# Will this change to a Trainium2 kernel pass its check?

The kernel runs 3 model parts in a row (fastc, vitl, phimoe) on the 8 cores of one Trainium2 chip. It is written with Tile and Bass and kept as a source tree under src/, which a build step joins into one file. The check builds it, runs it in the instruction-level simulator with the race detector on, and compares the outputs with a reference. The source before the change passes.

## The change

~~~diff
--- a/src/schedule.py
+++ b/src/schedule.py
@@ -72,7 +72,8 @@
     with opened(m, [h.shares[:, :, :]], 1) as cc:
         last_mlp(m, v, h, own)
         cc.send(shares_to_all(h))
-    stream.start(16, 17, 18, behind=(h.shares,))
+    stream.start(17, behind=(h.last_got,))
+    stream.start(16, 18, behind=(h.shares,))
     return own
 def phimoe(m, v, h, own):
     y1, y2 = [(t[:, :, :], t[:, 0, :]) for t in v.y1_all], (h.y2_all[:, :, :], h.y2_all[:, 0, :])
~~~

## Review

The diff moves stream number 17 in src/schedule.py from waiting behind h.shares to waiting behind h.last_got. Question: what surrounds the hunk in src/schedule.py, and which calls precede stream.start?

~~~text
$ cat -n src/schedule.py | sed -n '1,80p'
1	from src.common.exchange import in_written_order, on_core_0, opened
2	from src.common.names import BF16, SP
3	from src.common.stream import Stream
4	from src.fastc import attend as fc_attend
5	from src.fastc.conv import conv
6	from src.fastc.config import EPS
7	from src.fastc.ffn import ffn, then_norm
8	from src.fastc.final import rows_plan, second_group, store_rows, then_out, to_next, turn_out
9	from src.fastc.qkv import queries_keys, to_heads, values, values_to_heads
10	from src.fastc.start import Meanwhile, load_small, other_diagonals, start
11	from src.fastc.state import Fastc
12	from src.phimoe import attend as ph_attend
13	from src.phimoe.leave import collect, leave, mix_to_all
14	from src.phimoe.prepare import prepare, turn_keys
15	from src.phimoe.rows import shares_to_all
16	from src.phimoe.state import Phimoe
17	from src.vitl import attend as vl_attend
18	from src.vitl.config import PIECES
19	from src.vitl.enter import enter
20	from src.vitl.fold import Fold, fold_bias_now
21	from src.vitl.last import last_mlp
22	from src.vitl.mlp import Own, rest
23	from src.vitl.project import last_to_all, project, turn_bias
24	from src.vitl.state import Vitl
25	def fastc(m, f, v, h, stream):
26	    start(m, f, stream)
27	    ffn(m, f, f.xin, "f1", f.f1up, f.f1down, Meanwhile(m, f), then_norm(m, f, EPS), 3)
28	    with opened(m, [f.qT[0:64, :], f.kT[0:64, :]], 2) as cc:
29	        queries_keys(m, f)
30	        cc.send(*to_heads(f))
31	    with opened(m, [f.V[:, :, 0:64]], 3, "values") as cc:
32	        values(m, f)
33	        cc.send(*values_to_heads(f))
34	    other_diagonals(m, f)
35	    stream.start(3, 4, 5, 6, behind=(f.kT, f.V))
36	    with opened(m, [f.mix_got[0:84, :, :]], 1) as cc:
37	        fc_attend.attend(m, f)
38	        cc.send(fc_attend.to_owners(f))
39	    stream.start(8, 9, behind=(f.mix_got,))
40	    load_small(m, f, v, h)
41	    with opened(m, [c[:, :, :, :] for c in v.c_all], 2) as cc:
42	        conv(m, f)
43	        stream.start(10, 11)
44	        ffn(m, f, f.x, "f2", f.f2up, f.f2down, Fold(m, v), then_out(m, f), 5)
45	        turn_out(m, f, 0)
46	        cc.send(to_next(f, v, 0))
47	        second_group(m, f)
48	        fold_bias_now(m, v)
49	        turn_keys(m, h, (0, 1))
50	        turn_out(m, f, 1)
51	        cc.send(to_next(f, v, 1))
52	def vitl(m, f, v, h, stream, y0_all):
53	    turn_bias(m, v)
54	    enter(m, v)
55	    stream.start(12, behind=v.c_all)
56	    plan, outs = rows_plan(f, v, y0_all)
57	    with opened(m, outs, 2, "aside") as cc:
58	        cc.point_to_point(m, plan, outs)
59	    stream.start(7, 13, 14)
60	    v.load_late(m, h)
61	    with opened(m, [v.mix_got[:, :, :]], 1) as cc:
62	        vl_attend.attend(m, v)
63	        cc.send(vl_attend.to_owners(v))
64	    store_rows(m, f, y0_all)
65	    prepare(m, h)
66	    turn_keys(m, h, (2, 3))
67	    stream.start(15, behind=(v.mix_got,))
68	    own = Own(m, v)
69	    with opened(m, [h.last_got[:, :, :]], 1, "last") as cc:
70	        project(m, v, h, own)
71	        last_to_all(m, h, cc)
72	    with opened(m, [h.shares[:, :, :]], 1) as cc:
73	        last_mlp(m, v, h, own)
74	        cc.send(shares_to_all(h))
75	    stream.start(16, 17, 18, behind=(h.shares,))
76	    return own
77	def phimoe(m, v, h, own):
78	    y1, y2 = [(t[:, :, :], t[:, 0, :]) for t in v.y1_all], (h.y2_all[:, :, :], h.y2_all[:, 0, :])
79	    with opened(m, [out for out, _ in y1[:2]], 2, "aside") as cc:
80	        ph_attend.attend(m, h, own)
~~~

The lines showed that 17 started after 16 behind h.shares, received at line 74, while h.last_got is received at line 71. Question, from the import at line 3: what does Stream.start do with its numbers and behind, and which engine and semaphores does each load use?

~~~text
$ cat -n src/common/stream.py | sed -n '1,80p'
1	from src.common.engines import section, whole
2	from src.common.memory import RING, RING_AT, SLOT
3	from src.common.names import BF16
4	def hold(m, tensors):
5	    if tensors:
6	        m.nc.sync.keepalive_nop([m.nc.sync.lower_ap(whole(t)) for t in tensors])
7	class Batch:
8	    def __init__(self, m, done, name):
9	        self.done, self.sem, self.count, self.tensors = done, m.tc.alloc_semaphore("in_" + name), 0, []
10	    def load(self, queue, tensor, *moves):
11	        for out, src in moves:
12	            queue.dma_start(out=out, in_=src).then_inc(self.sem, 16)
13	        self.count += 16 * len(moves)
14	        self.tensors.append(tensor)
15	    def end(self):
16	        self.done.more[(self.sem, self.count)] = self.tensors
17	class Stream:
18	    def __init__(self, m):
19	        self.m, self.loads, self.sems = m, {}, {}
20	    def add(self, name, slot, inner, src, group=None):
21	        t = self.place(name, slot, inner, src.shape[0] // 128, src.shape[1])
22	        self.load(name, slot, t, [(t[:, :, :], src.rearrange("(k p) n -> p k n", p=128))], group)
23	        return t
24	    def place(self, name, slot, inner, k, n):
25	        return self.m.arena.on(name, [128, k, n], BF16, RING_AT + (slot % RING) * SLOT + inner)
26	    def add_at(self, name, slot, offset, src, group=None):
27	        t = self.m.arena.on(name, [128, src.shape[0] // 128, src.shape[1]], BF16, offset)
28	        self.load(name, slot, t, [(t[:, :, :], src.rearrange("(k p) n -> p k n", p=128))], group)
29	        return t
30	    def load(self, name, slot, tensor, moves, group=None):
31	        self.loads.setdefault(slot, []).append((group or name, tensor, moves))
32	    def start(self, *slots, behind=()):
33	        with section(self.m, "load") as done:
34	            hold(self.m, behind)
35	            self.emit(done, *slots)
36	            next(iter(done.more.values())).extend(behind)
37	    def emit(self, done, *slots, first=None):
38	        for s in slots:
39	            groups = {}
40	            for group, tensor, moves in self.loads.pop(s):
41	                groups.setdefault(group, []).append((tensor, moves))
42	            for n, (group, loads) in enumerate(groups.items()):
43	                if first is not None and n >= first:
44	                    self.loads.setdefault(s, []).extend((group, *load) for load in loads)
45	                    continue
46	                sem, count = self.sem(s, group), 0
47	                for tensor, moves in loads:
48	                    for out, src in moves:
49	                        self.m.nc.sync.dma_start(out=out, in_=src).then_inc(sem, 16)
50	                        count += 16
51	                done.more[(sem, count)] = [tensor for tensor, _ in loads]
52	    def sem(self, slot, group):
53	        place, groups = slot % RING, self.sems.setdefault(slot % RING, {})
54	        names = groups.setdefault(slot, [])
55	        if group not in names:
56	            names.append(group)
57	        n = names.index(group)
58	        if (place, n) not in self.sems:
59	            self.sems[place, n] = self.m.tc.alloc_semaphore(f"in_{place}_{n}")
60	        return self.sems[place, n]
~~~

Stream.start opens a load section on sync, holds there on the behind tensors, then issues DMAs whose semaphore comes from slot modulo RING and the group's index; place takes the address from slot modulo RING too, while add_at takes a given offset. Questions: which tensors load as which slots, what are last_got and shares, and what are RING, RING_AT and SLOT?

~~~text
$ grep -rnE 'last_got|\.shares|RING|\.add\(|\.add_at\(|stream\.(place|load|emit)' src
src/vitl/last.py:12:                last = nc.tensor.matmul(ps[j], lhsT=v.up[0][:, k, 128 * j : 128 * j + 128], rhs=h.last_got[:, k, :], start=k == 0, stop=k == 7)
src/vitl/last.py:16:        done.at(pe.now(), h.last_got, v.up[0])
src/vitl/project.py:60:    cc.from_core(m, 7, h.last_got[:, :, :], h.last_send[:, :, :])
src/vitl/state.py:6:from src.common.memory import RING_AT, SLOT
src/vitl/state.py:36:        self.y1_all = [m.arena.on(f"vl_y1_all{i}", [128, 8, width], BF16, RING_AT + 2 * SLOT + 16 * first) for i, (first, width, _) in enumerate(PIECES)]
src/vitl/state.py:37:        self.raw, self.folded = (stream.place(n, 6, b, k, width) for n, b, k, width in (("vl_raw", 0, 24, 128), ("vl_folded", 6144, 4, 384)))
src/vitl/state.py:38:        self.low = m.arena.on("vl_low", [128, 384], F32, RING_AT + 6 * SLOT + 9216)
src/vitl/state.py:39:        stream.load("vl_raw", 6, self.raw, [(self.raw[:, 8 * j + 4 * h : 8 * j + 4 * h + 4, :], i["vitl_w_" + k][512 * h : 512 * h + 512, :].rearrange("(p k) n -> p k n", k=4))
src/vitl/state.py:41:        self.wo = stream.add("vl_wo", 7, 0, i["vitl_w_o"])
src/vitl/state.py:43:        self.up = [stream.place(f"vl_up{j}", 8 + j, 0, 8, 1024) for j in range(4)]
src/vitl/state.py:44:        self.down = [stream.place(f"vl_down{j}", 12 + j, 0, 8, 1024) for j in range(3)] + [at("vl_down3", [128, 8, 1024], BF16)]
src/vitl/state.py:47:            stream.load(f"vl_up{j}", 8 + j, self.up[j], [(self.up[j][:, :, 128 * t : 128 * (t + n)], up[:, :, m.ds(u * 512, 128 * n)]) for t, u, n in parts])
src/vitl/state.py:48:            stream.load(f"vl_down{j}", 12 + j, self.down[j], [(self.down[j][:, t : t + n, :], down[:, m.ds(u * 4, n), :]) for t, u, n in parts])
src/schedule.py:69:    with opened(m, [h.last_got[:, :, :]], 1, "last") as cc:
src/schedule.py:72:    with opened(m, [h.shares[:, :, :]], 1) as cc:
src/schedule.py:75:    stream.start(16, 17, 18, behind=(h.shares,))
src/common/arena.py:1:from src.common.memory import FIXED_AT, PLAN, RING_AT, SLAB, SLOT, verify
src/common/arena.py:17:        assert RING_AT <= offset < FIXED_AT + SLOT
src/common/stream.py:2:from src.common.memory import RING, RING_AT, SLOT
src/common/stream.py:25:        return self.m.arena.on(name, [128, k, n], BF16, RING_AT + (slot % RING) * SLOT + inner)
src/common/stream.py:53:        place, groups = slot % RING, self.sems.setdefault(slot % RING, {})
src/common/memory.py:5:RING_AT, SLOT, RING = 61_440, 16_384, 8
src/common/memory.py:6:FIXED_AT = RING_AT + RING * SLOT
src/common/memory.py:110:    "ph_last_got": (28672, "project", "mlp"),
src/common/memory.py:148:        assert hi <= RING_AT or lo >= FIXED_AT + SLOT and hi <= SLAB, name
src/phimoe/rows.py:5:    return to_all(h.shares[:, :, :], h.share[:, :], "R p f -> S p R f")
src/phimoe/rows.py:11:        last = nc.tensor.matmul(y1, lhsT=m.const.ident[:, :], rhs=h.shares[:, r, :], start=r == 0, stop=r == 7)
src/phimoe/state.py:3:from src.common.memory import FIXED_AT, RING_AT, SLOT
src/phimoe/state.py:20:        self.last_got = at("ph_last_got", [128, 8, ROWS], BF16)
src/phimoe/state.py:24:        self.shares = at("ph_shares", [128, 8, 8 * ROWS], BF16)
src/phimoe/state.py:51:        self.wo = stream.add_at("ph_wo", 18, RING_AT + 8192, i["phimoe_w_o"])
src/phimoe/state.py:54:        t = m.arena.on("ph_w" + k, [128, 16, src.shape[1]], BF16, RING_AT + inner)
src/phimoe/state.py:55:        stream.load("ph_w" + k, slot, t, [(t[:, :, :].rearrange("p (c k) n -> p c (k n)", c=2), src.rearrange("(c p k) n -> p c (k n)", p=128, k=8))], "q" if k == "q" else "kv")
src/phimoe/attend.py:66:        done.at(m.pe.now(), m.const.ident, h.shares, h.avg, h.ones, h.diag, h.xT, h.sq, h.hT, h.wq, h.wk, h.wv, h.rot, h.raw, h.qk, h.keys, h.sT, h.ident32,
src/build.py:29:            out.add(n.name)
src/build.py:36:                out.add(n.id)
src/build.py:38:                out.add(n.name)
src/build.py:90:            top and self.strong.add(home)
src/build.py:96:                top and self.strong.add(home)
src/build.py:176:        seen.add(a)
(47 lines in all)
~~~

RING is 8, RING_AT 61440 and SLOT 16384; vl_up0 to vl_up3 lie in places 0 to 3, and the phimoe tensors load in src/phimoe/state.py. Question: at which offset does slot 17 load there, and what do slots 16 and 18 load?

~~~text
$ cat -n src/phimoe/state.py | sed -n '1,66p'
1	from src.common.columns import Columns
2	from src.common.names import BF16, F32
3	from src.common.memory import FIXED_AT, RING_AT, SLOT
4	from src.common.stream import Batch
5	from src.phimoe.config import OWN, ROWS
6	class Phimoe:
7	    def __init__(self, m, stream):
8	        at, i = m.arena.at, m.ins
9	        self.cols = Columns(m, "ph", [], spare=2)
10	        self.gb_rows, self.gb = at("ph_gb_rows", [4, 1024], BF16), at("ph_gb", [128, 8, 4], F32)
11	        self.own_rows = at("ph_own_rows", [128, 32], BF16)
12	        self.ident32 = at("ident32", [128, 128], F32)
13	        self.mask = at("ph_mask", [64, OWN], F32)
14	        self.tiles16 = at("ph_tiles16", [OWN, 4, OWN], BF16)
15	        self.rot = at("ph_rot", [128, 128], BF16)
16	        self.keys, self.values = (m.arena.on("ph_" + n, [128, OWN, 2, 128], BF16, FIXED_AT + b) for n, b in (("keys", 0), ("values", 8192)))
17	        self.flag = at("ph_flag", [128, 1], F32)
18	        self.avg = at("ph_avg", [128, 128], BF16)
19	        self.last_send = at("ph_last_send", [128, 8, ROWS], BF16)
20	        self.last_got = at("ph_last_got", [128, 8, ROWS], BF16)
21	        self.last_hid = at("ph_last_hid", [128, 4, ROWS], BF16)
22	        self.last_x = at("ph_last_x", [128, 8 * ROWS], F32)
23	        self.share = at("ph_share", [128, 8 * ROWS], BF16)
24	        self.shares = at("ph_shares", [128, 8, 8 * ROWS], BF16)
25	        self.xT = at("ph_xT", [128, 8, OWN], BF16)
26	        self.c = at("ph_c", [128, 8, OWN], F32)
27	        self.sq = at("ph_sq", [128, 8, OWN], BF16)
28	        self.root = at("ph_root", [128, 2], F32)
29	        self.diag = at("ph_diag", [OWN, OWN], F32)
30	        self.ones = at("ph_ones", [OWN, 128], F32)
31	        self.cn = at("ph_cn", [128, 8, OWN], F32)
32	        self.y1T = at("ph_y1T", [128, 8, ROWS], BF16)
33	        self.scaled = at("ph_scaled", [128, 2, 8, OWN], F32)
34	        self.hT = at("ph_hT", [128, 2, 8, OWN], BF16)
35	        self.raw = at("ph_raw", [128, 5, OWN], BF16)
36	        self.qk = at("ph_qk", [128, 5, OWN], BF16)
37	        self.vT = at("ph_vT", [128, OWN], BF16)
38	        self.v_new = at("ph_v_new", [OWN, 128], BF16)
39	        self.sT = at("ph_sT", [128, 2, 64], F32)
40	        self.s_new = at("ph_s_new", [64, OWN], F32)
41	        self.P = at("ph_P", [64, 272], F32)
42	        self.Pn = at("ph_Pn", [64, 272], BF16)
43	        self.PT = at("ph_PT", [128, 2, 64], BF16)
44	        self.PT_new = at("ph_PT_new", [OWN, 64], BF16)
45	        self.stats = at("ph_stats", [64, 8], F32)
46	        self.mix = at("ph_mix", [128, 64], BF16)
47	        self.mix_all = at("ph_mix_all", [128, 8, 64], BF16)
48	        self.mixT = at("ph_mixT", [128, 16, ROWS], BF16)
49	        self.y2_all = at("ph_y2_all", [ROWS, 8, 256], BF16)
50	        self.wq, self.wk, self.wv = (self.weight(m, stream, k, s, b, i["phimoe_w_" + k]) for k, s, b in (("q", 16, 7 * SLOT), ("k", 17, 0), ("v", 17, 4096)))
51	        self.wo = stream.add_at("ph_wo", 18, RING_AT + 8192, i["phimoe_w_o"])
52	    @staticmethod
53	    def weight(m, stream, k, slot, inner, src):
54	        t = m.arena.on("ph_w" + k, [128, 16, src.shape[1]], BF16, RING_AT + inner)
55	        stream.load("ph_w" + k, slot, t, [(t[:, :, :].rearrange("p (c k) n -> p c (k n)", c=2), src.rearrange("(c p k) n -> p c (k n)", p=128, k=8))], "q" if k == "q" else "kv")
56	        return t
57	    def load_small(self, batch, m):
58	        q, i, r = m.nc.sync, m.ins, self.cols.n - 2
59	        table = m.nc.inline_tensor(m.np.array([[r == 7] for r in range(8)], dtype="float32"), name="ph_last_core")
60	        batch.load(q, self.flag, (self.flag[:, :], table[m.ds(m.pid, 1), :].to_broadcast([128, 1])))
61	        self.cols.load(batch, q, [(self.cols.rows[r + j : r + j + 1, c : c + 64], i[k]) for j, k in enumerate(("phimoe_cos", "phimoe_sin")) for c in (0, 64)])
62	    def load_late(self, batch, q, ins):
63	        batch.load(q, self.gb_rows, *[(self.gb_rows[2 * j : 2 * j + 2, :], ins["phimoe_" + k].rearrange("(c n) -> c n", c=2)) for j, k in enumerate(("g_a", "b_a"))])
64	    def load(self, m, done):
65	        for t, k in ((self.keys, "phimoe_k_past"), (self.values, "phimoe_v_past")):
66	            batch = Batch(m, done, k)
~~~

The grep placed vl_up0 to vl_up3 by ring slot at lines 43 to 48 of src/vitl/state.py, and vl_down0 to vl_down2 likewise at slots 12 to 14. Question: what is loaded into each vl_up and vl_down tensor?

~~~text
$ cat -n src/vitl/state.py | sed -n '26,60p'
26	        self.mix_got = at("vl_mix_got", [128, 8, 128], BF16)
27	        self.mixT = at("vl_mixT", [128, 8, 128], BF16)
28	        self.xr = at("vl_xr", [128, 512], BF16)
29	        self.b_o = at("vl_b_o", [128, 1024], BF16)
30	        self.b_down = at("vl_b_down", [128, 1024], BF16)
31	        self.xb = at("vl_xb", [128, 1024], F32)
32	        self.norm = Norm(m, "vl_n", 128, 1, 1024)
33	        self.shift = at("vl_shift", [128, 1], F32)
34	        self.hT = at("vl_hT", [128, 8, 128], BF16)
35	        self.hid = [at(f"vl_hid{j}", [128, 8, 128], BF16) for j in range(4)]
36	        self.y1_all = [m.arena.on(f"vl_y1_all{i}", [128, 8, width], BF16, RING_AT + 2 * SLOT + 16 * first) for i, (first, width, _) in enumerate(PIECES)]
37	        self.raw, self.folded = (stream.place(n, 6, b, k, width) for n, b, k, width in (("vl_raw", 0, 24, 128), ("vl_folded", 6144, 4, 384)))
38	        self.low = m.arena.on("vl_low", [128, 384], F32, RING_AT + 6 * SLOT + 9216)
39	        stream.load("vl_raw", 6, self.raw, [(self.raw[:, 8 * j + 4 * h : 8 * j + 4 * h + 4, :], i["vitl_w_" + k][512 * h : 512 * h + 512, :].rearrange("(p k) n -> p k n", k=4))
40	                                            for j, k in enumerate("qkv") for h in range(2)])
41	        self.wo = stream.add("vl_wo", 7, 0, i["vitl_w_o"])
42	        up, down = (i["vitl_w_" + k].rearrange("(k p) n -> p k n", p=128) for k in ("up", "down"))
43	        self.up = [stream.place(f"vl_up{j}", 8 + j, 0, 8, 1024) for j in range(4)]
44	        self.down = [stream.place(f"vl_down{j}", 12 + j, 0, 8, 1024) for j in range(3)] + [at("vl_down3", [128, 8, 1024], BF16)]
45	        for j in range(4):
46	            parts = [(0, m.pid, 4), (4, (m.pid & 6) + ((m.pid + 1) & 1), 4)] if j == 0 else [(0, ((m.pid & 6) + 2 * j) & 6, 8)]
47	            stream.load(f"vl_up{j}", 8 + j, self.up[j], [(self.up[j][:, :, 128 * t : 128 * (t + n)], up[:, :, m.ds(u * 512, 128 * n)]) for t, u, n in parts])
48	            stream.load(f"vl_down{j}", 12 + j, self.down[j], [(self.down[j][:, t : t + n, :], down[:, m.ds(u * 4, n), :]) for t, u, n in parts])
49	        self.up2 = at("vl_up2", [128, 2, 32], F32)
50	        self.b_up = at("vl_b_up", [128, 32], F32)
51	    def load(self, batch, q, ins):
52	        self.cols.load(batch, q)
53	        rows = lambda k, h: ins[f"vitl_{k}_a"][512 * h : 512 * h + 512].rearrange("(p k) -> p k", k=4)
54	        batch.load(q, self.gb16, *[(self.gb16[:, j, 4 * h : 4 * h + 4], rows(k, h)) for j, k in enumerate("gb") for h in range(2)])
55	        batch.load(q, self.bv, (self.bv[:, :], ins["vitl_b_v"].unsqueeze(0)))
56	    def load_late(self, m, h):
57	        q, i = m.nc.sync, m.ins
58	        with section(m, "vl_load_late") as done:
59	            batch = Batch(m, done, "late")
60	            batch.load(q, self.b_o, (self.b_o[0:1, :], i["vitl_b_o"].unsqueeze(0)))
~~~

The grep showed last_mlp reading h.last_got and v.up[0] at lines 12 to 16 of src/vitl/last.py. Question: which vl_up and vl_down tensors does last_mlp read, and on which engine, before shares are sent?

~~~text
$ cat -n src/vitl/last.py | sed -n '1,50p'
1	from src.common.engines import section
2	from src.common.names import ACT, ALU
3	from src.phimoe.config import LAST, ROWS
4	from src.vitl.config import SLOPE
5	def last_mlp(m, v, h, own):
6	    nc, pe, act, dve, rows = m.nc, m.pe, m.act, m.dve, slice(LAST, LAST + ROWS)
7	    with section(m, "vl_last") as done:
8	        own.begin(done)
9	        ps = [m.arena.bank(6)[:, ROWS * j : ROWS * j + ROWS] for j in range(4)]
10	        for j in range(4):
11	            for k in range(8):
12	                last = nc.tensor.matmul(ps[j], lhsT=v.up[0][:, k, 128 * j : 128 * j + 128], rhs=h.last_got[:, k, :], start=k == 0, stop=k == 7)
13	        act.wait(pe.did(last))
14	        for j in range(4):
15	            hid = act.did(nc.scalar.activation(out=h.last_hid[:, j, :], in_=ps[j], func=ACT.Silu, scale=SLOPE, bias=v.b_up[:, j : j + 1]))
16	        done.at(pe.now(), h.last_got, v.up[0])
17	        x = m.arena.bank(7)[:, 0:256]
18	        for k in range(8):
19	            last = nc.tensor.transpose(x[:, ROWS * k : ROWS * k + ROWS], v.xb[rows, k:1024:8], h.ident32[rows, rows])
20	        dve.wait(pe.did(last))
21	        kept = dve.did(nc.vector.tensor_scalar(h.last_x[:, :], x, h.flag[:, 0:1], None, ALU.mult))
22	        own.up(1)
23	        share, ended = m.arena.bank(6)[:, 128:384], []
24	        def second():
25	            pe.wait(hid)
26	            for k in range(8):
27	                for j in range(4):
28	                    last = nc.tensor.matmul(share[:, ROWS * k : ROWS * k + ROWS], lhsT=v.down[0][:, j, k:1024:8], rhs=h.last_hid[:, j, :], start=j == 0, stop=j == 3)
29	                    if k < 7 or j < 3:
30	                        yield
31	            ended.append(pe.did(last))
32	        own.up(4, between=second())
33	        dve.wait(*ended, kept)
34	        made = dve.did(nc.vector.scalar_tensor_tensor(h.share[:, :], share, 1 / SLOPE, h.last_x[:, :], ALU.mult, ALU.add))
35	        done.at(ended[0], v.xb, h.ident32, v.down[0], h.last_hid, m.arena.pairs[3])
36	        done.at(hid, h.last_hid, v.b_up, m.arena.pairs[3])
37	        done.at(made, h.last_x, h.flag, h.share, m.arena.pairs[3])
38	        own.up(11)
39	        own.down(28)
40	        own.end()
~~~

Slot 17 loads wk and wv at RING_AT plus 0 and 4096; src/vitl/state.py line 43 puts vl_up0 in place 0, the same bytes, read at line 12 of last.py. Hazards: overwriting vl_up0, a wait blocking sync, reused semaphore counts. Question: what does a section record of its readers and writers?

~~~text
$ cat -n src/common/engines.py | sed -n '1,80p'
1	from contextlib import contextmanager
2	class Line:
3	    def __init__(self, sem, engine):
4	        self.engine, self.sem, self.n, self.seen = engine, sem, 0, {}
5	    def did(self, ins):
6	        ins.then_inc(self.sem, 1)
7	        self.n += 1
8	        return self, self.n
9	    def wait(self, *ticks):
10	        for tick in ticks:
11	            if tick is None:
12	                continue
13	            line, n = tick
14	            if self.seen.get(line, 0) < n:
15	                self.engine.wait_ge(line.sem, n)
16	                self.seen[line] = n
17	    def now(self):
18	        return self, self.n
19	class Done:
20	    def __init__(self):
21	        self.pe, self.act, self.dve, self.pool, self.more = [], [], [], [], {}
22	    def at(self, tick, *tensors):
23	        line, n = tick
24	        self.more.setdefault((line.sem, n), []).extend(tensors)
25	@contextmanager
26	def section(m, name):
27	    lines = {"pe": m.pe, "act": m.act, "dve": m.dve, "pool": m.pool}
28	    for line in lines.values():
29	        line.n, line.seen = 0, {}
30	    done, table = Done(), {}
31	    with m.tc.tile_critical(name=name, done=table):
32	        yield done
33	        for key, line in lines.items():
34	            tensors = getattr(done, key)
35	            assert line.n > 0 or not tensors, (name, key)
36	            if line.n:
37	                table.setdefault((line.sem, line.n), []).extend(whole(t) for t in tensors)
38	        for key, tensors in done.more.items():
39	            table.setdefault(key, []).extend(whole(t) for t in tensors)
40	def whole(t):
41	    return t[(slice(None),) * len(t.shape)]
42	class Banks:
43	    def __init__(self, m, banks):
44	        self.m, self.banks, self.turn, self.free = m, banks, 0, {}
45	    def take(self):
46	        b = self.banks[self.turn % len(self.banks)]
47	        self.turn += 1
48	        self.m.pe.wait(self.free.get(b))
49	        return b
50	    def give(self, b, tick):
51	        self.free[b] = tick
~~~

Lines 8, 22, 32, 38 and 39 of last.py call own.begin, own.up and own.down, whose bodies were not shown; the import at line 22 of schedule.py names src/vitl/mlp.py. Question: until when does Own read v.up[0] and the down tensors, and where does it record that?

~~~text
$ cat -n src/vitl/mlp.py | sed -n '1,80p'
1	from src.common.engines import Banks, section
2	from src.common.names import ACT, ALU
3	from src.common.norms import in_turn
4	from src.vitl.config import PIECES, SLOPE
5	class Own:
6	    def __init__(self, m, v):
7	        self.m, self.v, self.t, self.piece, self.k = m, v, 0, 0, 0
8	    def begin(self, done, banks=(0, 1, 2, 3)):
9	        self.done, self.banks, self.made, self.used = done, Banks(self.m, banks), {}, {}
10	    def end(self):
11	        for tick, tensor in self.used.values():
12	            self.done.at(tick, tensor)
13	    def use(self, tick, *tensors):
14	        for t in tensors:
15	            self.used[tick[0], id(t)] = tick, t
16	    def up(self, n, hT={}, between=iter(())):
17	        m, v, nc = self.m, self.v, self.m.nc
18	        for t in range(self.t, self.t + n):
19	            b, w = self.banks.take(), v.up[t // 8]
20	            ps = m.arena.bank(b)[:, 0:128]
21	            for i, k in enumerate(in_turn(8)):
22	                m.pe.wait(hT.get(k))
23	                next(between, None)
24	                last = nc.tensor.matmul(ps, lhsT=w[:, k, t % 8 * 128 : t % 8 * 128 + 128], rhs=v.hT[:, k, :], start=i == 0, stop=i == 7)
25	            ready = m.pe.did(last)
26	            m.act.wait(ready)
27	            self.made[t] = m.act.did(nc.scalar.activation(out=v.hid[t // 8][:, t % 8, :], in_=ps, func=ACT.Silu, scale=SLOPE, bias=v.b_up[:, t : t + 1]))
28	            self.banks.give(b, self.made[t])
29	            self.use(ready, w, v.hT, m.arena.pairs[b // 2])
30	            self.use(self.made[t], v.hid[t // 8], v.b_up, m.arena.pairs[b // 2])
31	        self.t += n
32	    def down(self, n):
33	        m, v, nc = self.m, self.v, self.m.nc
34	        for i in range(n):
35	            (first, width, b), k = PIECES[self.piece], self.k
36	            ps, pair = m.arena.bank(b)[:, 0:width], m.arena.pairs[b // 2]
37	            m.pe.wait(self.made.get(k), None if k else self.banks.free.get(b))
38	            last = nc.tensor.matmul(ps, lhsT=v.hid[k // 8][:, k % 8, :], rhs=v.down[k // 8][:, k % 8, first : first + width], start=k == 0, stop=k == 31)
39	            self.k = (k + 1) % 32
40	            if k % 8 == 7 or i == n - 1:
41	                ready = m.pe.did(last)
42	                self.use(ready, v.hid[k // 8], v.down[k // 8], pair)
43	            if k == 31:
44	                m.dve.wait(ready)
45	                y1 = v.y1_all[self.piece]
46	                made = m.dve.did(nc.vector.scalar_tensor_tensor(y1[:, 0, :], ps, 1 / SLOPE, v.xb[:, first : first + width], ALU.mult, ALU.add))
47	                self.use(made, y1, v.xb, pair)
48	                self.piece += 1
49	def rest(m, v, own, n):
50	    with section(m, "vl_rest") as done:
51	        own.begin(done)
52	        own.down(n)
53	        own.end()
~~~

The hold in stream.py lines 4 to 6 waits on a tensor received inside opened, and both h.last_got and h.shares are such tensors by schedule.py lines 69 and 72. Question: who writes these tensors, and on which semaphores?

~~~text
$ cat -n src/common/exchange.py | sed -n '1,80p'
1	from contextlib import contextmanager
2	from concourse import mybir
3	from concourse.replica_groups import get_cc_xor_peer_info
4	from src.common.names import EVERYONE
5	class Opened:
6	    def __init__(self, cc):
7	        self.cc, self.sems = cc, iter(cc.sems)
8	    def send(self, *moves):
9	        for out, src, kind, pattern, sizes in moves:
10	            sem = next(self.sems)
11	            inc = self.cc.remote_dma_broadcast_einops(out, src, remote_sem=sem, sizes=sizes, exact_deps=True, **{kind: pattern})
12	            self.cc.wait_inc(sem, inc, acquire=[out])
13	    def gather(self, m, *moves):
14	        sems = [next(self.sems) for _ in moves]
15	        for arm in m.tc.SwitchCoreId([mybir.EngineType.Pool], n=128):
16	            rank = arm.logical % 8
17	            if not rank:
18	                self.cc.wait_entry_barrier(synchronizes=[out for out, _ in moves])
19	            for sem, (out, src) in zip(sems, moves):
20	                if rank:
21	                    self.cc.remote_dma(out[:, rank, :], src, remote_sem=sem, **route(arm, 0))
22	                else:
23	                    inc = sum(route(arm, r)["dma_engine_mask"].bit_count() for r in range(1, 8))
24	                    self.cc.wait_inc(sem, inc, acquire=[out])
25	    def point_to_point(self, m, plan, outs):
26	        sems = [next(self.sems) for _ in outs]
27	        for arm in m.tc.SwitchCoreId([mybir.EngineType.Pool], n=128):
28	            rank = arm.logical % 8
29	            for to, n, out, src in plan[rank]:
30	                self.cc.remote_dma(out, src, remote_sem=sems[n], **route(arm, to))
31	            if not plan[rank]:
32	                self.cc.wait_entry_barrier(synchronizes=outs)
33	            for n, out in enumerate(outs):
34	                inc = sum(route(arm, r)["dma_engine_mask"].bit_count() for r in range(8) for to, k, *_ in plan[r] if (to, k) == (rank, n))
35	                if inc:
36	                    self.cc.wait_inc(sems[n], inc, acquire=[out])
37	    def from_core(self, m, rank, out, src):
38	        sem = next(self.sems)
39	        for arm in m.tc.SwitchCoreId([mybir.EngineType.Pool], n=128):
40	            if arm.logical % 8 == rank:
41	                for r in (0, 1, 2, 3, 4, 5, 6, 7):
42	                    self.cc.remote_dma(out, src, remote_sem=sem, **route(arm, r))
43	            else:
44	                self.cc.wait_entry_barrier(synchronizes=[out])
45	            self.cc.wait_inc(sem, route(arm, rank)["dma_engine_mask"].bit_count(), acquire=[out])
46	@contextmanager
47	def opened(m, outs, sends, stream=None):
48	    with m.tc.collective(replica_groups=EVERYONE, shared_outs=outs, sems=sends, stream=stream) as cc:
49	        yield Opened(cc)
50	def route(arm, rank):
51	    to = get_cc_xor_peer_info(arm.logical, arm.logical % 8 ^ rank)
52	    return dict(pid=to.peer_pid, routing_id=to.peer_routing_id, dma_engine_mask=to.peer_dma_mask)
53	def on_core_0(m, engine):
54	    for arm in m.tc.SwitchCoreId([engine], n=128):
55	        if arm.logical % 8 == 0:
56	            yield
57	def in_written_order(m):
58	    return m.tc.manual_schedule(engines={mybir.EngineType.Pool, mybir.EngineType.SP})
59	def to_all(out, src, pattern, **sizes):
60	    return out, src, "repeat", pattern, sizes or None
61	def swap(out, src, pattern, **sizes):
62	    return out, src, "rearrange", pattern, sizes or None
~~~

vl_up0's later use is line 12 of last.py; Own.use records ticks for up and down. memory.py line 110 places ph_last_got at 28672 from project to mlp. Question: which tensors share those bytes in later phases, and does ph_shares overlap them?

~~~text
$ cat -n src/common/memory.py | sed -n '86,160p'
86	    "vl_PT1": (6144, "vattend", "vattend"),
87	    "vl_mix_send": (18432, "vattend", "project"),
88	    "vl_mix_got": (20480, "vattend", "mlp"),
89	    "vl_xr": (24576, "enter", "project"),
90	    "vl_b_down": (35840, "vattend", "project"),
91	    "ph_cols": (210752, "keys", "pattend"),
92	    "ph_gb": (210784, "keys", "pattend"),
93	    "ph_own_rows": (211904, "keys", "leave"),
94	    "ident32": (210944, "keys", "pattend"),
95	    "ph_mask": (211456, "keys", "pattend"),
96	    "ph_tiles16": (211520, "keys", "keys"),
97	    "ph_rot": (211648, "keys", "pattend"),
98	    "ph_avg": (14912, "keys", "pattend"),
99	    "ph_ones": (15168, "keys", "pattend"),
100	    "vl_mixT": (22528, "project", "project"),
101	    "vl_xb": (31744, "project", "leave"),
102	    "vl_n_stats": (37888, "project", "project"),
103	    "vl_n_mv": (27648, "project", "project"),
104	    "vl_n_rstd": (27680, "project", "project"),
105	    "vl_shift": (27712, "project", "project"),
106	    "vl_n_xn0": (38016, "project", "project"),
107	    "vl_hT": (40096, "project", "pattend"),
108	    "ph_last_send": (59392, "project", "mlp"),
109	    "vl_down3": (43008, "keys", "leave"),
110	    "ph_last_got": (28672, "project", "mlp"),
111	    "vl_hid0": (2048, "mlp", "leave"),
112	    "vl_hid1": (4096, "mlp", "leave"),
113	    "vl_hid2": (6144, "mlp", "leave"),
114	    "vl_hid3": (8192, "mlp", "leave"),
115	    "ph_last_x": (59904, "mlp", "mlp"),
116	    "ph_last_hid": (60928, "mlp", "mlp"),
117	    "ph_share": (12800, "mlp", "pattend"),
118	    "ph_shares": (22528, "mlp", "pattend"),
119	    "ph_y1T": (29184, "pattend", "leave"),
120	    "ph_xT": (15680, "pattend", "pattend"),
121	    "ph_c": (15936, "pattend", "pattend"),
122	    "ph_sq": (16448, "pattend", "pattend"),
123	    "ph_diag": (16704, "pattend", "pattend"),
124	    "ph_root": (13312, "keys", "pattend"),
125	    "ph_cn": (16768, "pattend", "pattend"),
126	    "ph_scaled": (17280, "pattend", "pattend"),
127	    "ph_hT": (18304, "pattend", "pattend"),
128	    "ph_raw": (18944, "pattend", "pattend"),
129	    "ph_qk": (19104, "pattend", "pattend"),
130	    "ph_vT": (19264, "pattend", "pattend"),
131	    "ph_v_new": (19296, "pattend", "pattend"),
132	    "ph_sT": (19552, "pattend", "pattend"),
133	    "ph_s_new": (20064, "pattend", "pattend"),
134	    "ph_P": (20128, "pattend", "pattend"),
135	    "ph_Pn": (21216, "pattend", "pattend"),
136	    "ph_PT": (21760, "pattend", "pattend"),
137	    "ph_PT_new": (22016, "pattend", "pattend"),
138	    "ph_stats": (22144, "pattend", "pattend"),
139	    "ph_mix": (22176, "pattend", "leave"),
140	    "ph_mix_all": (26624, "pattend", "leave"),
141	    "ph_mixT": (13376, "leave", "leave"),
142	    "ph_y2_all": (22528, "leave", "leave"),
143	}
144	def verify(sizes):
145	    index = STAGES.index
146	    spans = [(name, at, at + sizes[name], index(held[i]), index(held[i + 1])) for name, (at, *held) in PLAN.items() for i in range(0, len(held), 2)]
147	    for i, (name, lo, hi, first, last) in enumerate(spans):
148	        assert hi <= RING_AT or lo >= FIXED_AT + SLOT and hi <= SLAB, name
149	        for other, lo2, hi2, first2, last2 in spans[i + 1 :]:
150	            apart = hi <= lo2 or hi2 <= lo or last < first2 or last2 < first
151	            assert apart, f"{name} and {other} want the same bytes at the same time"
~~~

By memory.py, ph_last_got starts at 28672, ph_shares at 22528 and ph_y1T at 29184, so the plan's check at lines 144 to 151 governs them. vl_up1 shares semaphore in_1_0 with slot 17. Questions: where does Own.up read tiles before last_mlp, and which slots start where?

~~~text
$ grep -rnE 'own\.(up|down|begin|end)\(|def (on|at|bank)\b|tile_from|alloc_tile|\.tile\(|_overlap|slab|\.emit\(|stream\.start\(|OWN, |^ROWS|LAST =|keepalive' src
src/vitl/last.py:8:        own.begin(done)
src/vitl/last.py:22:        own.up(1)
src/vitl/last.py:32:        own.up(4, between=second())
src/vitl/last.py:38:        own.up(11)
src/vitl/last.py:39:        own.down(28)
src/vitl/last.py:40:        own.end()
src/vitl/mlp.py:51:        own.begin(done)
src/vitl/mlp.py:52:        own.down(n)
src/vitl/mlp.py:53:        own.end()
src/vitl/project.py:53:        own.begin(done, (0, 1, 3))
src/vitl/project.py:54:        own.up(12, dict(enumerate(ticks)))
src/vitl/project.py:55:        own.end()
src/schedule.py:35:    stream.start(3, 4, 5, 6, behind=(f.kT, f.V))
src/schedule.py:39:    stream.start(8, 9, behind=(f.mix_got,))
src/schedule.py:43:        stream.start(10, 11)
src/schedule.py:55:    stream.start(12, behind=v.c_all)
src/schedule.py:59:    stream.start(7, 13, 14)
src/schedule.py:67:    stream.start(15, behind=(v.mix_got,))
src/schedule.py:75:    stream.start(16, 17, 18, behind=(h.shares,))
src/common/arena.py:8:        self.slab = nc.alloc_sbuf_tensor("slab", [128, SLAB // 4], F32)
src/common/arena.py:10:    def at(self, name, shape, dtype):
src/common/arena.py:16:    def on(self, name, shape, dtype, offset):
src/common/arena.py:22:    def bank(self, i):
src/common/engines.py:22:    def at(self, tick, *tensors):
src/common/stream.py:6:        m.nc.sync.keepalive_nop([m.nc.sync.lower_ap(whole(t)) for t in tensors])
src/common/stream.py:35:            self.emit(done, *slots)
src/phimoe/config.py:1:ROWS, WIDTH = 32, 2048
src/phimoe/config.py:3:LAST = 96
src/phimoe/rows.py:3:from src.phimoe.config import EPS, OWN, ROWS
src/phimoe/rows.py:14:    t = dve.did(nc.vector.tensor_copy(out=h.xT[:, :, :], in_=y1[:, :, m.ds(half * OWN, OWN)]))
src/phimoe/rows.py:15:    own.up(1)
src/phimoe/rows.py:25:    own.up(2)
src/phimoe/rows.py:26:    var = m.arena.bank(7)[0:OWN, 32:33]
src/phimoe/rows.py:31:    pool.wait(dve.did(nc.vector.tensor_scalar(h.root[0:OWN, 0:1], var, EPS, None, ALU.add)))
src/phimoe/rows.py:33:    diag = dve.did(nc.vector.tensor_scalar(h.diag[:, :], h.ident32[0:OWN, 0:OWN], h.root[0:OWN, 1:2], None, ALU.mult))
src/phimoe/rows.py:34:    own.up(1)
src/phimoe/rows.py:35:    own.down(6)
src/phimoe/rows.py:43:    own.down(14)
src/phimoe/state.py:5:from src.phimoe.config import OWN, ROWS
src/phimoe/state.py:14:        self.tiles16 = at("ph_tiles16", [OWN, 4, OWN], BF16)
(74 lines in all)
~~~

The tiles read by up: 12 in project.py line 54, then t 12 to 27 in last.py, so vl_up1 is still read after line 16; arena binding was not shown in detail. Question, from tile_critical in engines.py line 31: how do the docs say done semaphores are counted and ordered?

~~~text
$ grep -rnE 'tile_critical|critical.*(clear|reset|zero)|(clear|reset).*(semaphore|critical)|done=' docs
(library or docs, not printed)
~~~

By the docs, counts in done run from each section's entry, so sections may share a semaphore, and Tile shares the ordering. How Tile orders a reused count internally was not read. Question for the check: does slot 17, held by h.last_got alone, stay ordered after the reads of vl_up0 and the waits on in_1_0?

## Verdict

1. The change gives slot 17 (wk, wv) its own load section ahead of 16 and 18. Its sync hold (stream.py 4-6) is on h.last_got instead of h.shares.
2. Bytes: state.py 50-54 puts wk and wv at RING_AT + 0 and + 4096, inside vl_up0 (vitl/state.py 43). project.py 54 covers t 0 to 11, and last.py 22 goes on at t 12, which mlp.py 19 takes from vl_up1. The last matmuls on vl_up0 are thus last.py 12; the PE tick of line 13 is what line 16 lists for vl_up0. Before, shares arrived after that; now this tick must order the DMA. How accesses to overlapping tensors are tracked was not read; likely it covers this.
3. Semaphore: slots 9 and 17 share in_1_0 (17 % 8 = 1, group index 0; stream.py 52-60). PE uses vl_up1 in project at t 8 to 11, before the tick of line 13, so its wait on slot 9 likely precedes the new increments. Counts are relative to each section's entry.
4. h.last_got: ph_shares is 8 * 256 * 2 = 4096 bytes, 22528 to 26624; ph_last_got starts at 28672 and ends at 29184, where ph_y1T starts. The late hold reads live data.
5. Blocking: last_got arrives before last_mlp, and the line 13 tick needs nothing from this load, so no cycle was seen.
6. The tracking of vl_up0 weighs most and stays open in the library; likely it holds, and the kernel passes.

Forecast: passes.

## The check

~~~text
tile_stack_fastc_vitl_phimoe.py: 39 modules, 2009 lines
Relative error of output 0 in the simulator: 3.701e-03
Relative error of output 1 in the simulator: 4.550e-03
Relative error of output 2 in the simulator: 5.667e-03
1 passed
~~~

## What the pass rests on

The changed kernel passed with relative errors up to 5.667e-03; the pass does not show which wait made it safe. Question for this run: does the section with slot 17 rest on the PE tick that line 16 of src/vitl/last.py lists for v.up[0], when that tensor is listed one matmul into its reads instead?

Line 16 of src/vitl/last.py lists v.up[0] under the PE tick of the last of its 32 matmuls. Slot 17 now starts behind h.last_got, so this tick is likely what holds the sync DMAs of wk and wv off the vl_up0 bytes they overwrite at RING_AT + 0 and + 4096. Listed under a tick of the first matmul instead, those DMAs could begin while PE still reads the weights for the other 31, with nothing ordering the two: a data race.

~~~diff
--- a/src/vitl/last.py
+++ b/src/vitl/last.py
@@ -10,10 +10,13 @@
         for j in range(4):
             for k in range(8):
                 last = nc.tensor.matmul(ps[j], lhsT=v.up[0][:, k, 128 * j : 128 * j + 128], rhs=h.last_got[:, k, :], start=k == 0, stop=k == 7)
+                if j == 0 and k == 0:
+                    early = pe.did(last)
         act.wait(pe.did(last))
         for j in range(4):
             hid = act.did(nc.scalar.activation(out=h.last_hid[:, j, :], in_=ps[j], func=ACT.Silu, scale=SLOPE, bias=v.b_up[:, j : j + 1]))
-        done.at(pe.now(), h.last_got, v.up[0])
+        done.at(pe.now(), h.last_got)
+        done.at(early, v.up[0])
         x = m.arena.bank(7)[:, 0:256]
         for k in range(8):
             last = nc.tensor.transpose(x[:, ROWS * k : ROWS * k + ROWS], v.xb[rows, k:1024:8], h.ident32[rows, rows])
~~~

Likely a data race: the race detector should raise RaceCondition between a sync DMA writing ph_wk or ph_wv and a PE matmul of last_mlp reading vl_up0.

~~~text
tile_stack_fastc_vitl_phimoe.py: 39 modules, 2012 lines
E   concourse.bass_interp.WorkerRaceCondition: Worker process crashed during simulation: 4 (exit code 1), 7 (exit code 1), 8 (exit code 1)
E   Worker 4 raised bass_rust.RaceCondition: Single-core race (core 3)
E   WRITE(timed_kernel/ph_wk_266) without proper synchronization with prior op READ(timed_kernel/vl_up0_211) which is PE instruction #1406, but this WRITE is only synchronized with PE instructions through #1405. The current op is SDMA packets on HWDGE queue of SP (qSPDynamicHW) engines 0,1,2,3,4,5,6,7,8,9,10,11,12,13,14,15 (#81 on engine 0).
E   Prior Instruction I-4321 :  PE Matmult out=[dt.float32@banks67_set:[[1024, 128], [1, 32]]] in=[dt.bfloat16@timed_kernel/ph_last_got_235_set+32:[[256, 128], [1, 32]], dt.bfloat16@timed_kernel/vl_up0_211_set+1024:[[8192, 128], [1, 128]]] start_tensor_calc=False stop_tensor_calc=False tile_size=(128, 128) tile_position=(0, 0)  layer=timed_kernel
E   Current Instruction I-4629 :  SP DMACopy wait:S[did_pe]>=284 out=[dt.bfloat16@timed_kernel/ph_wk_266_set:[[2048, 128], [1024, 2], [1, 1024]]] in=[dt.bfloat16@phimoe_w_k_set:[[1024, 128], [131072, 2], [1, 1024]]] queue=qSPDynamicHW mode=Copy oob_is_err=True cce_op=AluOpType.bypass single_packet=False ant_dge_precooked=True  update:S[in_1_0]+=16 layer=timed_kernel
E   Prior READ AP: PhysicalAccessPattern(ap=[[8192, 128], [1, 128]], offset=1024, dtype=dt.bfloat16, dynamic_ap_info=None, memref='timed_kernel/vl_up0_211', memsetref='timed_kernel/vl_up0_211_set', shape_register=None, bass_ap=None)
E   Current WRITE AP: PhysicalAccessPattern(ap=[[2048, 128], [1024, 2], [1, 1024]], offset=0, dtype=dt.bfloat16, dynamic_ap_info=None, memref='timed_kernel/ph_wk_266', memsetref='timed_kernel/ph_wk_266_set', shape_register=None, bass_ap=None)
E   Shadow view of prior READ:1598
E   Shadow view of current WRITE:1763
E   Prior Instruction Traceback:
E     File "test_sim_stack_fastc_vitl_phimoe.py", line 1161, in test_tile_stack_fastc_vitl_phimoe
E       _rtest()
E     File "test_sim_stack_fastc_vitl_phimoe.py", line 867, in test_tile_stack_fastc_vitl_phimoe
E       _ret = tile_stack_fastc_vitl_phimoe_kernel(tc, ins, outs)
E     File "src/main.py:12, in tile_stack_fastc_vitl_phimoe_kernel
E       schedule__run(common_machine__Machine(tc, ins, outs))
E     File "src/schedule.py:103, in schedule__run
E       schedule__phimoe(m, v, h, schedule__vitl(m, f, v, h, stream, y0_all))
E     File "src/schedule.py:73, in schedule__vitl
E       vitl_last__last_mlp(m, v, h, own)
E     File "src/vitl/last.py:12, in vitl_last__last_mlp
E       last = nc.tensor.matmul(ps[j], lhsT=v.up[0][:, k, 128 * j : 128 * j + 128], rhs=h.last_got[:, k, :], start=k == 0, stop=k == 7)
E   Current Instruction Traceback:
E     File "test_sim_stack_fastc_vitl_phimoe.py", line 1161, in test_tile_stack_fastc_vitl_phimoe
E       _rtest()
E     File "test_sim_stack_fastc_vitl_phimoe.py", line 867, in test_tile_stack_fastc_vitl_phimoe
E       _ret = tile_stack_fastc_vitl_phimoe_kernel(tc, ins, outs)
E     File "src/main.py:12, in tile_stack_fastc_vitl_phimoe_kernel
E       schedule__run(common_machine__Machine(tc, ins, outs))
E     File "src/schedule.py:103, in schedule__run
E       schedule__phimoe(m, v, h, schedule__vitl(m, f, v, h, stream, y0_all))
E     File "src/schedule.py:75, in schedule__vitl
E       stream.start(17, behind=(h.last_got,))
E     File "src/common/stream.py:35, in start
E       self.emit(done, *slots)
E     File "src/common/stream.py:49, in emit
E       self.m.nc.sync.dma_start(out=out, in_=src).then_inc(sem, 16)
E   caused by RuntimeError: in instruction I-4629: OpDebugInfo(OpDebugInfoData { op_name: None, tensorizer_id: None, filename: Some("tile_stack_fastc_vitl_phimoe.py"), lineno: Some(398), bass_funcname: Some("common_stream__Stream.emit"), kernel_name: Some("test_tile_stack_fastc_vitl_phimoe:timed_kernel"), 
E   (The other workers' errors are in this exception's `raised`, and on stderr.)
1 failed
~~~

## Why

Slot 17 loads ph_wk and ph_wv at RING_AT + 0 and + 4096, inside vl_up0. Line 16 of src/vitl/last.py lists v.up[0] under the PE tick of the last of the 32 matmuls of line 12, and the changed kernel passed. With v.up[0] listed under the first matmul's tick, the run raised RaceCondition: the SP DMA into ph_wk was synchronized with PE only through #1405, while matmul #1406 read vl_up0. The hold on h.last_got was in place there and did not order that read. The runs do not isolate the sharing of in_1_0 by slots 9 and 17.

To carry away: the load over vl_up0 held with that tensor listed at the tick of its last read in last_mlp, and raced with it listed at the first.

Read before the verdict: src/schedule.py:1-80, src/common/stream.py:1-80, src/phimoe/state.py:1-66, src/vitl/state.py:26-60, src/vitl/last.py:1-50, src/common/engines.py:1-80, src/vitl/mlp.py:1-80, src/common/exchange.py:1-80, src/common/memory.py:86-160.
